# Will this change to a Trainium2 kernel pass its check?

The kernel runs 3 model parts in a row (whispd, granmoe, helium) on the 8 cores of one Trainium2 chip. It is written with Tile and Bass and kept as a source tree under src/, which a build step joins into one file. The check builds it, runs it in the instruction-level simulator with the race detector on, and compares the outputs with a reference. The source before the change passes.

## The change

~~~diff
--- a/src/common/stream.py
+++ b/src/common/stream.py
@@ -1,8 +1,7 @@
 RING = 8
-SHARED = 9
 class Load:
     def __init__(self, name, dst, src, after=(), ahead=RING):
-        self.name, self.dst, self.src, self.after, self.ahead, self.even = name, dst, src, after, ahead, ahead
+        self.name, self.dst, self.src, self.after, self.ahead = name, dst, src, after, ahead
 def slot(k, i):
     return k.sem(f"stream.{i % RING}")
 def complete(k, engine, i):
@@ -14,16 +13,7 @@
         for before in sorted({i - load.ahead, i - RING}):
             if before >= 0:
                 complete(k, k.sp, before)
-        if i >= SHARED:
-            before = i - load.even
-            k.sp.wait_op(slot(k, before), _even_only(k, 16 * (before // RING + 1)), "sem-ge")
         k.sp.dma_start(out=load.dst, in_=load.src).then_inc(slot(k, i), 16)
-def _even_only(k, count):
-    if not hasattr(k, "sp_counts"):
-        k.sp_counts, k.sp_rank = {}, k.sp.partition_id()
-    if count not in k.sp_counts:
-        k.sp_counts[count] = k.sp.snap(count - k.sp_rank % 2 * count)
-    return k.sp_counts[count]
 def need(k, engine, index, name):
     complete(k, engine, index[name])
 
--- a/src/pace.py
+++ b/src/pace.py
@@ -1,14 +1,13 @@
 STEPS = (
-    ("wo.0", 8, ()),
-    ("wg1.6", 8, (("cross.mix_t", 3), ("cross.row", 4))),
-    ("wg2.0", 8, (("mlp.part", 2),)),
-    ("wg2.2", 8, (("hand.act", 1), ("hand.dve", 1))),
+    ("wup.4", 6, (("self.dve", 9), ("self.act", 4))),
+    ("wg1.4", 6, (("cross.mix_t", 3), ("cross.row", 4))),
+    ("wd1.3", 6, (("mlp.part", 2),)),
+    ("wg2.0", 6, (("hand.act", 1), ("hand.dve", 1))),
 )
-EVEN = 6
 def set(loads):
     steps, ahead = {name: (n, after) for name, n, after in STEPS}, loads[0].ahead
     for load in loads:
         ahead, after = steps.pop(load.name, (ahead, ()))
-        load.ahead, load.even, load.after = ahead, min(ahead, EVEN), (*after, *load.after)
+        load.ahead, load.after = ahead, (*after, *load.after)
     assert not steps, steps
 
--- a/src/schedule.py
+++ b/src/schedule.py
@@ -78,17 +78,17 @@
         if i < 5:
             cross_kv.turned(k, i + 1, index)
             cross_kv.lifted(k, i + 1)
-        if i > 1:
+        if i == 1:
+            out_proj.first(k, index)
+        else:
             cross_kv.product_keys(k, i, index)
             cross_kv.keys_copied(k, i)
         cross_kv.product_values(k, i, index)
         cross_kv.values_copied(k, i)
+        if i % 2:
+            cross_kv.piece(k, i // 2)
         if i == 2:
             out_proj.seed_x(k, index)
-        if i % 2:
-            cross_kv.piece(k, i // 2)
-        if i == 1:
-            out_proj.first(k, index)
         if i == 3:
             cross_q.seed(k)
             norms.other_gains(k)
@@ -136,7 +136,7 @@
     cache.keys(k, 1, index)
     combine.gather_helium(k)
     cache.keys(k, 2, index)
-    warm.spin(k, 16, bank=4)
+    warm.spin(k, 8, bank=4)
     helium_tokens.emit(k)
     combine.scattered(k)
     settle_whispd(k)
~~~

## Review

The diff rewrites src/common/stream.py, src/pace.py and two spots in src/schedule.py, where out_proj.first moves ahead of cross_kv.product_values for i equal to 1. This read of src/schedule.py around the first hunk asks in which order the calls stand before and after that spot.

~~~text
$ cat -n src/schedule.py | sed -n '40,119p'
40	    cross_attention(k, index)
41	    feed_forward(k, index)
42	def self_attention(k, index):
43	    t = k.t
44	    wait(k, k.pe, ("consts.pool", 1), ("consts.dve", 2))
45	    warm.spin(k, 30, bank=3)
46	    norms.statistics(k, index)
47	    norms.normalize(k)
48	    cross_kv.turned(k, 0, index)
49	    cross_kv.lifted(k, 0)
50	    norms.first_gains(k)
51	    qkv.seed(k)
52	    biases.keys(k)
53	    norms.turn_in(k)
54	    cross_kv.product_keys(k, 0, index)
55	    cross_kv.keys_copied(k, 0)
56	    consts.below_keys(k, 3, 8)
57	    cross_kv.product_values(k, 0, index)
58	    cross_kv.values_copied(k, 0)
59	    qkv.queries(k, index)
60	    qkv.keys(k, index)
61	    cross_kv.turned(k, 1, index)
62	    cross_kv.lifted(k, 1)
63	    self_attn.scores(k)
64	    self_attn.maxima(k)
65	    consts.below_keys(k, 8, 12)
66	    qkv.values(k, index)
67	    self_attn.rows(k)
68	    biases.values(k)
69	    self_attn.shift(k)
70	    self_attn.mix(k)
71	    cross_kv.product_keys(k, 1, index)
72	    self_attn.turned(k)
73	    cross_kv.keys_copied(k, 1)
74	    source_tiles(k, index)
75	    out_proj.collect(k, "heads", k.t.sum_in)
76	def source_tiles(k, index):
77	    for i in range(1, 6):
78	        if i < 5:
79	            cross_kv.turned(k, i + 1, index)
80	            cross_kv.lifted(k, i + 1)
81	        if i > 1:
82	            cross_kv.product_keys(k, i, index)
83	            cross_kv.keys_copied(k, i)
84	        cross_kv.product_values(k, i, index)
85	        cross_kv.values_copied(k, i)
86	        if i == 2:
87	            out_proj.seed_x(k, index)
88	        if i % 2:
89	            cross_kv.piece(k, i // 2)
90	        if i == 1:
91	            out_proj.first(k, index)
92	        if i == 3:
93	            cross_q.seed(k)
94	            norms.other_gains(k)
95	def cross_attention(k, index):
96	    t = k.t
97	    wait(k, k.pe, ("kv.keys", 12))
98	    warm.spin(k, 24, bank=6)
99	    norms.before_cross(k)
100	    cross_q.emit(k, index)
101	    warm.spin(k, 8, bank=6)
102	    cross_attn.emit(k, index, lambda: out_proj.seed_bias(k))
103	    wait(k, k.pe, ("cross.mix_t", 3), ("cross.row", 4))
104	    out_proj.add(k, "heads2", t.sum_own2)
105	    warm.spin(k, 24, bank=3)
106	    mlp.seed(k)
107	    granmoe_tokens.gain(k)
108	    consts.emit_folds(k)
109	    cache.rotation(k)
110	    out_proj.collect(k, "heads2", t.sum_in2)
111	def feed_forward(k, index):
112	    warm.spin(k, NORM, bank=3)
113	    norms.before_mlp(k)
114	    tables.gelu(k)
115	    mlp.up(k, index)
116	    mlp.quarter(k)
117	    tables.logs(k)
118	    mlp.down(k, index)
119	    handover.scatter(k)
~~~

The lines showed that at i equal to 1 the old order is product_values, values_copied, piece(0), first, and the change puts first ahead of those three. Following the name out_proj.first from the diff, this look asks where its module and those of cross_kv functions are defined.

~~~text
$ grep -rnE '^def (first|add|collect|seed_x|seed_bias|product_values|product_keys|values_copied|keys_copied|piece|turned|lifted|mix|rows|shift|spin|complete|issue|need|wait|emit_loads)\(' src
src/common/warm.py:1:def spin(k, count, bank=7):
src/common/stream.py:8:def complete(k, engine, i):
src/common/stream.py:10:def issue(k, loads, first=0, end=None):
src/common/stream.py:27:def need(k, engine, index, name):
src/common/order.py:1:def wait(k, engine, *conditions):
src/whispd/cross_attn.py:51:def mix(k, h):
src/whispd/cross_attn.py:103:def turned(k, n):
src/whispd/cross_kv.py:15:def turned(k, i, index):
src/whispd/cross_kv.py:20:def lifted(k, i):
src/whispd/cross_kv.py:24:def product_keys(k, i, index):
src/whispd/cross_kv.py:33:def product_values(k, i, index):
src/whispd/cross_kv.py:39:def keys_copied(k, i):
src/whispd/cross_kv.py:42:def values_copied(k, i):
src/whispd/cross_kv.py:46:def piece(k, n):
src/whispd/handover.py:42:def rows(k):
src/whispd/self_attn.py:27:def rows(k):
src/whispd/self_attn.py:36:def shift(k):
src/whispd/self_attn.py:50:def mix(k):
src/whispd/self_attn.py:62:def turned(k):
src/whispd/out_proj.py:22:def add(k, name, part, signal=False):
src/whispd/out_proj.py:27:def collect(k, name, slots):
src/whispd/out_proj.py:31:def first(k, index):
src/whispd/out_proj.py:41:def seed_x(k, index):
src/whispd/out_proj.py:47:def seed_bias(k):
src/granmoe/experts.py:35:def turned(k, e):
src/helium/attend.py:42:def turned(k):
src/helium/attend.py:56:def mix(k, index):
~~~

The grep placed first at src/whispd/out_proj.py line 31 and product_values at src/whispd/cross_kv.py line 33. This read of out_proj.py asks which tiles first reads and writes, which PSUM it fills and what it waits on.

~~~text
$ cat -n src/whispd/out_proj.py | sed -n '1,60p'
1	from src.common import exchange
2	from src.common.kinds import ds
3	from src.common.matmul import chain, row
4	from src.common.order import wait
5	from src.common.stream import need
6	from src.whispd.config import B_CO, E, ROWS
7	HALVES = ((0, 0, 512), (1, 512, 768))
8	EVEN = ((2, 0, 384), (4, 384, 768))
9	PAIR, THIRD = slice(0, 2 * E), slice(2 * E, 3 * E)
10	def product(k, name, banks, weights, mixed, index, chunks=(0, 1)):
11	    w, last = getattr(k.t, weights), []
12	    for c in chunks:
13	        need(k, k.pe, index, f"{weights}.{c}")
14	    rows = (128, E)
15	    for bank, lo, hi in banks:
16	        pairs = [(mixed[0 : rows[c], c, :], w[0 : rows[c], c, lo:hi]) for c in chunks]
17	        last.append(chain(k.pe, k.ps[bank][0:ROWS, 0 : hi - lo], pairs, opens=0 in chunks))
18	    return last
19	def send(k, name, own, slots, *after):
20	    wait(k, k.pool, *after)
21	    exchange.to_half(k, name, lambda n: (slots[:, n, :], own[:]))
22	def add(k, name, part, signal=False):
23	    for bank, lo, hi in HALVES:
24	        last = chain(k.pe, k.ps[bank][0:ROWS, 0 : hi - lo], [(k.t.ident[0:ROWS, 0:ROWS], part[:, lo:hi])])
25	        if signal:
26	            last.then_inc(k.sem(name + ".pe"), 1)
27	def collect(k, name, slots):
28	    for n, bits in enumerate(exchange.OTHERS):
29	        exchange.landed(k, k.pe, f"{name}.{bits}", exchange.EACH)
30	        add(k, name, slots[:, n, :], signal=n == 2)
31	def first(k, index):
32	    t = k.t
33	    wait(k, k.pe, ("self.dve", 8), ("bias.dve", 3))
34	    for last in product(k, "heads", HALVES, "wo", t.mix_t, index):
35	        last.then_inc(k.sem("self.pe"), 1)
36	    wait(k, k.dve, ("self.pe", 8))
37	    k.dve.tensor_copy(out=t.sum_own[:, 0:512], in_=k.ps[0][0:ROWS, :]).then_inc(k.sem("self.dve"), 1)
38	    wait(k, k.act, ("self.pe", 9))
39	    k.act.copy(out=t.sum_own[:, 512:768], in_=k.ps[1][0:ROWS, 0:256]).then_inc(k.sem("self.act"), 1)
40	    send(k, "heads", t.sum_own, t.sum_in, ("self.dve", 9), ("self.act", 4))
41	def seed_x(k, index):
42	    need(k, k.pe, index, "x")
43	    wait(k, k.pe, ("vec.out", 32), ("consts.pool", 4), ("self.dve", 9), ("self.act", 4))
44	    x = k.t.x[:].rearrange("q p d -> q (p d)")
45	    for bank, lo, hi in HALVES:
46	        chain(k.pe, k.ps[bank][0:ROWS, 0 : hi - lo], [(k.t.seat[:], x[:, ds(k.at.pe_half + lo, hi - lo)])])
47	def seed_bias(k):
48	    wait(k, k.pe, ("vec.mlp", 80), ("ln_c.dve", 5), ("ln_c.act", 3))
49	    for bank, lo, hi in HALVES:
50	        row(k.pe, k.ps[bank][0:ROWS, 0 : hi - lo], k.t.ones[0:1, 0:96], k.t.rows[0:1, B_CO + lo : B_CO + hi])
51	def residual(k, name):
52	    return [(k.ps[bank][0:ROWS, 0 : hi - lo], lo, [(name + ".pe", bank + 1)]) for bank, lo, hi in HALVES]
~~~

The same grep placed the cross_kv functions in src/whispd/cross_kv.py from line 15 to line 46. This read asks which PSUM tiles, semaphores and engines product_values, values_copied and piece use, since out_proj.first moves ahead of them.

~~~text
$ cat -n src/whispd/cross_kv.py | sed -n '1,70p'
1	from src.common import exchange
2	from src.common.matmul import chain
3	from src.common.order import wait
4	from src.common.stream import need
5	from src.common.transpose import turn
6	from src.whispd import biases
7	from src.whispd.config import E, HEADS, WIDE
8	from src.whispd.qkv import pair_and_third
9	OWN = 6
10	PIECES = ((0, 2), (2, 4), (4, 6))
11	KEYS = (6, 3, 6, 5, 6, 5)
12	VALUES = (0, 2, 3, 2, 3, 2)
13	def values(t, i):
14	    return t.values_c[:, i, 0 : HEADS * WIDE].rearrange("p (h e) -> p h e", h=HEADS)
15	def turned(k, i, index):
16	    t = k.t
17	    need(k, k.pe, index, f"mem.{(0, 1, 1, 3, 3, 3)[i]}")
18	    wait(k, k.pe, ("kv.mem_t", i))
19	    turn(k.pe, [(k.pb[7][:, c * 128 : c * 128 + 128], t.mem[:, i, c:768:6]) for c in range(6)], t.ident).then_inc(k.sem("kv.turned"), 1)
20	def lifted(k, i):
21	    t = k.t
22	    wait(k, k.act, ("kv.turned", i + 1), ("kv.pv", max(i - 1, 0)))
23	    k.act.copy(out=t.mem_t[:, i % 2], in_=k.pb[7][:, 0:768].rearrange("p (c r) -> p c r", c=6)).then_inc(k.sem("kv.mem_t"), 1)
24	def product_keys(k, i, index):
25	    t, ps, mem_t = k.t, k.ps[KEYS[i]], k.t.mem_t[:, i % 2]
26	    if i == 0:
27	        need(k, k.pe, index, "wck.0")
28	        wait(k, k.pe, ("bias.dve", 2))
29	    wait(k, k.pe, ("kv.keys", max(2 * i - 2, 0)), ("kv.mem_t", i + 1))
30	    for n, (out, cols) in enumerate(pair_and_third(ps, 128)):
31	        last = chain(k.pe, out, [(t.wck[:, c, cols], mem_t[:, c, :]) for c in range(6)], opens=n == 0)
32	    last.then_inc(k.sem("kv.pk"), 1)
33	def product_values(k, i, index):
34	    t, mem_t = k.t, k.t.mem_t[:, i % 2]
35	    if i == 0:
36	        need(k, k.pe, index, "wcv.0")
37	    wait(k, k.pe, ("kv.vals", max(i - 1, 0)), ("kv.mem_t", i + 1), *((("kv.keys", 4),) if i == 2 else ()))
38	    chain(k.pe, k.ps[VALUES[i]][:, 0:192], [(mem_t[:, c, :], t.wcv[:, c, :]) for c in range(6)], opens=True).then_inc(k.sem("kv.pv"), 1)
39	def keys_copied(k, i):
40	    wait(k, k.dve, ("kv.pk", i + 1), ("bias.dve", 2))
41	    biases.keys_out(k, k.t.keys_c[0:E, i], k.ps[KEYS[i]], 0, 128, k.sem("kv.keys"))
42	def values_copied(k, i):
43	    wait(k, k.act, ("kv.pv", i + 1))
44	    by_head = k.ps[VALUES[i]][:, 0:192].rearrange("r (h e) -> r h e", h=HEADS)
45	    k.act.copy(out=values(k.t, i)[:, :, 0:E], in_=by_head).then_inc(k.sem("kv.vals"), 1)
46	def piece(k, n):
47	    t, (lo, hi) = k.t, PIECES[n]
48	    wait(k, k.pool, ("kv.keys", 2 * hi), ("kv.vals", hi))
49	    flat = lambda ap: ap.rearrange("p i h e -> p (i h e)")
50	    exchange.across_halves(k, f"kv.in{n}", [
51	        (flat(t.keys_c[0:E, OWN + lo : OWN + hi]), flat(t.keys_c[0:E, lo:hi])),
52	        tuple(t.values_c[:, a + lo : a + hi].rearrange("p i w -> p (i w)") for a in (OWN, 0)),
53	    ])
~~~

The two reads showed first filling banks 0 and 1 behind self.dve 8 and bias.dve 3, product_values(1) filling bank 2 without naming a reader of that bank, and piece(0) and send sharing the pool engine. From the names in the pace and stream hunks, this look asks where Load, pace, EVEN, SHARED and sp_rank are used.

~~~text
$ grep -rnE 'Load\(|pace|SHARED|sp_rank|sp_counts|pace\.EVEN|issue\(|ahead|mlp\.part|hand\.act|hand\.dve' src
src/pace.py:4:    ("wg2.0", 8, (("mlp.part", 2),)),
src/pace.py:5:    ("wg2.2", 8, (("hand.act", 1), ("hand.dve", 1))),
src/pace.py:9:    steps, ahead = {name: (n, after) for name, n, after in STEPS}, loads[0].ahead
src/pace.py:11:        ahead, after = steps.pop(load.name, (ahead, ()))
src/pace.py:12:        load.ahead, load.even, load.after = ahead, min(ahead, EVEN), (*after, *load.after)
src/schedule.py:1:from src import pace
src/schedule.py:15:    pace.set(every)
src/schedule.py:23:    stream.issue(k, every, 0, 1)
src/schedule.py:25:    stream.issue(k, every, 1)
src/common/arena.py:2:from types import SimpleNamespace
src/common/arena.py:21:    t = SimpleNamespace()
src/common/stream.py:2:SHARED = 9
src/common/stream.py:4:    def __init__(self, name, dst, src, after=(), ahead=RING):
src/common/stream.py:5:        self.name, self.dst, self.src, self.after, self.ahead, self.even = name, dst, src, after, ahead, ahead
src/common/stream.py:10:def issue(k, loads, first=0, end=None):
src/common/stream.py:14:        for before in sorted({i - load.ahead, i - RING}):
src/common/stream.py:17:        if i >= SHARED:
src/common/stream.py:22:    if not hasattr(k, "sp_counts"):
src/common/stream.py:23:        k.sp_counts, k.sp_rank = {}, k.sp.partition_id()
src/common/stream.py:24:    if count not in k.sp_counts:
src/common/stream.py:25:        k.sp_counts[count] = k.sp.snap(count - k.sp_rank % 2 * count)
src/common/stream.py:26:    return k.sp_counts[count]
src/common/context.py:1:from types import SimpleNamespace
src/common/context.py:17:        self.at = SimpleNamespace(
src/whispd/handover.py:20:    wait(k, k.pool, ("mlp.part", 2))
src/whispd/handover.py:39:    k.act.copy(out=t.own[:, 0:512], in_=k.ps[3][0:OWN, :]).then_inc(k.sem("hand.act"), 1)
src/whispd/handover.py:41:    k.dve.tensor_copy(out=t.own[:, 512:768], in_=k.ps[1][0:OWN, 0:256]).then_inc(k.sem("hand.dve"), 1)
src/whispd/handover.py:43:    wait(k, k.pool, ("hand.act", 1), ("hand.dve", 1), ("moe.hid", 3))
src/whispd/mlp.py:48:        k.dve.tensor_tensor(out=t.part[:, lo:hi], in0=k.ps[6 + bank][0:ROWS, 0 : hi - lo], in1=t.quarter_x[:, lo:hi], op=ADD).then_inc(k.sem("mlp.part"), 1)
src/whispd/loads.py:24:    return [Load(f"{dst}.{i}", w[:, n * i : n * i + n, :], src[:, n * i : n * i + n, :]) for i in range(pieces)]
src/whispd/loads.py:27:    return [Load(f"{dst}.0", w[:, 0, :], src[0:128, :]), Load(f"{dst}.1", w[0 : c.E, 1, :], src[128:192, :])]
src/whispd/loads.py:30:    mem = [Load(f"mem.{a}", k.t.mem[:, a:b, :], mem[:, a:b, :]) for a, b in ((0, 1), (1, 3), (3, 6))]
src/whispd/loads.py:32:    down = [Load(f"wdown.{m}", k.t.wdown[:, m, :], down[:, m, :]) for m in range(6)]
src/whispd/loads.py:34:        Load("x", k.t.x[0:96], k.ins["whispd_x"].rearrange("(p r) d -> r p d", p=2)),
src/granmoe/tokens.py:37:    wait(k, k.pe, ("moe.sq", 1), ("hand.act", 1))
src/granmoe/experts.py:16:            wait(k, k.pe, ("mlp.act", 2), ("mlp.part", 2))
src/granmoe/experts.py:45:    wait(k, k.pe, ("consts.dve", 9), ("hand.act", 1), ("hand.dve", 1))
src/granmoe/loads.py:16:                out += [Load(f"{short}{e}.{s + c}", dst[:, s + c : s + c + 2, :], rows[:, c : c + 2, :]) for c in range(0, n, 2)]
src/granmoe/loads.py:18:        out += [Load(f"wd{e}.{c}", dst[:, c, :], rows[:, c, :]) for c in range(4)]
src/helium/loads.py:16:        out += [Load(f"{name}_cache.{n}", dst[:, 8 * n : 8 * n + 8, :], src[:, 8 * n : 8 * n + 8, :], after) for n in range(3)]
(42 lines in all)
~~~

The grep showed pace.set called at line 15 of src/schedule.py and issue at lines 23 and 25, with Load built in three loads.py files and no use of sp_rank outside stream.py. It did not show load order. This read of src/whispd/loads.py asks where x, mem, wo and wup.4 stand in that list.

~~~text
$ cat -n src/whispd/loads.py | sed -n '1,60p'
1	from src.common.stream import Load
2	from src.common.vectors import as_row, by_partition
3	from src.whispd import config as c
4	GAINS = {"g_a": c.GAIN_A, "b_a": c.BIAS_A, "g_c": c.GAIN_C, "b_c": c.BIAS_C, "g_m": c.GAIN_M, "b_m": c.BIAS_M}
5	ROWS = {"b_q": c.B_Q, "b_k": c.B_K, "b_v": c.B_V, "b_ck": c.B_CK, "b_cv": c.B_CV, "b_cq": c.B_CQ, "b_co": c.B_CO, "b_up": c.B_UP, "b_down": c.B_DOWN}
6	def vector(k, name):
7	    src = k.ins["whispd_" + name]
8	    if name in GAINS:
9	        return k.t.gains_in[:, GAINS[name] : GAINS[name] + 6], by_partition(src[:], 6)
10	    return k.t.rows[0:1, ROWS[name] : ROWS[name] + src.shape[0]], as_row(src[:])
11	GROUPS = {
12	    "gain": ("g_a", "b_a"),
13	    "keys": ("b_q", "b_ck", "b_k"),
14	    "values": ("b_cv", "b_v"),
15	    "cross": ("g_c", "b_c", "b_cq"),
16	    "mlp": ("b_co", "g_m", "b_m", "b_up", "b_down"),
17	}
18	def group(k, name):
19	    return [vector(k, v) for v in GROUPS[name]]
20	def below_x(k):
21	    return [(k.t.x[96:97, i, :], as_row(k.ins["whispd_b_o"][:])) for i in range(2)]
22	def _rows(k, dst, name, pieces=1):
23	    w, src, n = getattr(k.t, dst), k.ins["whispd_" + name].rearrange("(p c) n -> p c n", c=6), 6 // pieces
24	    return [Load(f"{dst}.{i}", w[:, n * i : n * i + n, :], src[:, n * i : n * i + n, :]) for i in range(pieces)]
25	def _heads(k, dst, name):
26	    w, src = getattr(k.t, dst), k.ins["whispd_" + name]
27	    return [Load(f"{dst}.0", w[:, 0, :], src[0:128, :]), Load(f"{dst}.1", w[0 : c.E, 1, :], src[128:192, :])]
28	def weights(k):
29	    mem = k.ins["whispd_mem"].rearrange("(p i) d -> p i d", p=128)
30	    mem = [Load(f"mem.{a}", k.t.mem[:, a:b, :], mem[:, a:b, :]) for a, b in ((0, 1), (1, 3), (3, 6))]
31	    down = k.ins["whispd_w_down"].rearrange("(m p) n -> p m n", p=128)
32	    down = [Load(f"wdown.{m}", k.t.wdown[:, m, :], down[:, m, :]) for m in range(6)]
33	    return [
34	        Load("x", k.t.x[0:96], k.ins["whispd_x"].rearrange("(p r) d -> r p d", p=2)),
35	        mem[0],
36	        *_rows(k, "wck", "w_ck"),
37	        *_rows(k, "wcv", "w_cv"),
38	        *_rows(k, "wq", "w_q"),
39	        *_rows(k, "wk", "w_k"),
40	        mem[1],
41	        *_rows(k, "wv", "w_v"),
42	        mem[2],
43	        *_heads(k, "wo", "w_o"),
44	        *_rows(k, "wcq", "w_cq"),
45	        *_heads(k, "wco", "w_co"),
46	        *_rows(k, "wup", "w_up", 6),
47	        *down,
48	    ]
~~~

The grep pointed to src/common/arena.py as the place where the tiles are gathered. This read asks which byte ranges the regions there cover, above all for the tiles for wo, wup, wg1, wd1 and wg2 whose loads the pace hunk gates differently.

~~~text
$ cat -n src/common/arena.py | sed -n '1,80p'
1	import math
2	from types import SimpleNamespace
3	from concourse import mybir
4	from src.common.kinds import BF16, F32, width
5	FIRST, END = 16512, 229344
6	REGIONS = {}
7	_at = 0
8	for _name, _size in (("stream", 59904), ("experts", 98304), ("consts", 11904), ("state", 42720)):
9	    REGIONS[_name] = (_at, _size)
10	    _at += _size
11	assert FIRST + _at <= END, FIRST + _at
12	def lay(region, start, rows):
13	    out, at = [], start
14	    for name, shape, dtype in rows:
15	        size = math.prod(shape[1:]) * width(dtype)
16	        out.append((name, shape, dtype, region, at))
17	        at += -(-size // 32) * 32
18	    assert at <= REGIONS[region][1], (region, start, at)
19	    return out, at
20	def place(nc, placings):
21	    t = SimpleNamespace()
22	    for name, shape, dtype, region, at in placings:
23	        tensor = nc.alloc_sbuf_tensor_at(name, list(shape), dtype, offset=FIRST + REGIONS[region][0] + at)
24	        setattr(t, name, tensor)
25	    return t
26	def banks(psum):
27	    wide = psum[:, :].bitcast(BF16)
28	    f32 = [psum[:, 512 * b : 512 * (b + 1)] for b in range(8)]
29	    b16 = [wide[:, 1024 * b : 1024 * (b + 1)] for b in range(8)]
30	    return f32, b16
31	def slab(nc):
32	    return (
33	        nc.sbuf_tensor("slab", [128, END - FIRST], mybir.dt.uint8),
34	        nc.psum_tensor("banks", [128, 8 * 512], F32),
35	    )
~~~

The grep named src/granmoe/loads.py lines 16 and 18 as the builders of wg, wu and wd loads. This read asks which destinations those loads have and whether they carry their own after conditions independent of the pace steps.

~~~text
$ cat -n src/granmoe/loads.py | sed -n '1,40p'
1	from src.common.stream import Load
2	from src.granmoe.config import BLOCKS, EXPERTS
3	def vectors(k):
4	    gain = k.ins["granmoe_g_m"]
5	    rows = [(k.t.moe_gain_in[:, s : s + n], gain[f : f + 128 * n].rearrange("(p c) -> p c", c=n)) for s, f, n in BLOCKS]
6	    return rows + [(k.t.gates[:], k.ins["granmoe_gates"][:, :])]
7	def block(slot):
8	    return slot // 2 * 2
9	def weights(k):
10	    out = []
11	    for e in range(EXPERTS):
12	        for short, name in (("wg", "gate"), ("wu", "up")):
13	            src, dst = k.ins["granmoe_w_" + name], getattr(k.t, f"{short}{e}")
14	            for s, f, n in BLOCKS:
15	                rows = src[e, f : f + 128 * n, :].rearrange("(p c) n -> p c n", c=n)
16	                out += [Load(f"{short}{e}.{s + c}", dst[:, s + c : s + c + 2, :], rows[:, c : c + 2, :]) for c in range(0, n, 2)]
17	        rows, dst = k.ins["granmoe_w_down"][e].rearrange("(p c) n -> p c n", c=4), getattr(k.t, f"wd{e}")
18	        out += [Load(f"wd{e}.{c}", dst[:, c, :], rows[:, c, :]) for c in range(4)]
19	    return out
~~~

The lines answered that load order: x first, mem.3 ahead of wo.0, then wcq, wco, wup and wdown; arena.py gave regions but no tile offsets, and the granmoe loads carry no conditions of their own. From send and piece, which use src.common.exchange, this read asks whether their order on the pool engine carries a handshake or a shared count.

~~~text
$ cat -n src/common/exchange.py | sed -n '1,70p'
1	from src.common import routes
2	LANDED = 16
3	EACH = 8
4	WITHIN = 4 * EACH
5	ACROSS = 16
6	OTHERS = (2, 4, 6)
7	ROOT = 0
8	def meet(k):
9	    k.pool.remote_sem_update_broadcast(k.sem("meet"), k.sem("meet.left"), replica_group_size=8)
10	def gather(k, name, out, src, pattern, **sizes):
11	    return k.pool.remote_dma_broadcast_einops(out, src, k.sem(name), k.sem(name + ".left"), repeat=pattern, sizes=sizes or None)
12	def scatter(k, name, out, src, pattern, **sizes):
13	    return k.pool.remote_dma_broadcast_einops(out, src, k.sem(name), k.sem(name + ".left"), rearrange=pattern, sizes=sizes or None)
14	def within_half(k, name, out_src):
15	    for arm, rank in routes.arms(k):
16	        for to in routes.by_distance(rank, range(routes.half(rank), 8, 2)):
17	            routes.send(k, arm, to, routes.engines(rank, to), *out_src(routes.group(rank), routes.group(to)), name)
18	def to_half(k, name, out_src):
19	    for arm, rank in routes.arms(k):
20	        for n in (1, 2, 0):
21	            to = rank ^ OTHERS[n]
22	            routes.send(k, arm, to, routes.engines(rank, to), *out_src(n), f"{name}.{OTHERS[n]}", left=name)
23	def across_halves(k, name, moves):
24	    for arm, rank in routes.arms(k):
25	        for out, src in moves:
26	            routes.send(k, arm, rank ^ 1, routes.ALL, out, src, name)
27	def to_all(k, name, out_src_of_rank):
28	    for arm, rank in routes.arms(k):
29	        if move := out_src_of_rank(rank):
30	            for to in routes.by_distance(rank, range(8)):
31	                routes.send(k, arm, to, routes.engines(rank, to), *move, name)
32	def to_root(k, name, out_src_of_rank):
33	    for arm, rank in routes.arms(k):
34	        if move := out_src_of_rank(rank):
35	            routes.send(k, arm, ROOT, routes.engines(rank, ROOT), *move, name)
36	def landed(k, engine, name, count=LANDED):
37	    engine.wait_ge(k.sem(name), count)
38	def left(k, engine, *sends):
39	    for name, count in sends:
40	        engine.wait_ge(k.sem(name + ".left"), count)
41	def at_root(k, *arrivals):
42	    for _, rank in routes.arms(k):
43	        if rank == ROOT:
44	            for name, count in arrivals:
45	                landed(k, k.pool, name, count)
46	def out(k, name):
47	    k.pool.nop().then_inc(k.sem(f"out.{name}"), 1)
48	def left_by_some(k, name, count, ranks):
49	    for _, rank in routes.arms(k):
50	        if rank in ranks:
51	            left(k, k.pool, (name, count))
52	def blank_elsewhere(k, *tensors):
53	    for _, rank in routes.arms(k):
54	        for i, tensor in enumerate(tensors if rank != ROOT else ()):
55	            k.pool.wait_ge(k.sem("blank"), i)
56	            k.pool.memset(tensor[:], 0.0).then_inc(k.sem("blank"), 1)
57	            k.pool.wait_ge(k.sem("blank"), i + 1)
~~~

The exchange lines showed sends under separate names with no handshake, so an earlier send meets a peer's sum_in unguarded in these lines. From sum_in, the wait on self.dve and the weight names, this look asks where those tiles are laid and who increments self.dve, self.act and self.pe.

~~~text
$ grep -rnE '\("(sum_in|sum_own|mix_t|mem_t|mem|wo|wup|wdown|x|values_c)"|f"(wg|wd|wu)|need\(k, k.pe, index, f"\{|lay\(|ps\[2\]|"self\.(pe|dve|act)"' src
src/common/arena.py:12:def lay(region, start, rows):
src/common/plan.py:3:PLACES, END = lay("consts", 0, [
src/whispd/cross_q.py:9:    wait(k, k.pe, ("vec.cross", 48), ("self.dve", 8))
src/whispd/handover.py:28:        last = chain(k.pe, k.ps[2][:, OWN * s : OWN * s + OWN], [(t.slices[:, first : first + 127 * step + 1 : step], t.fold24[:])], opens=s == 0)
src/whispd/handover.py:31:    k.dve.tensor_copy(out=t.own_t[:].rearrange("p s j -> p (s j)"), in_=k.ps[2][:, 0 : OWN * len(CHUNKS)]).then_inc(k.sem("hand.t"), 1)
src/whispd/mlp.py:21:        need(k, k.pe, index, f"wup.{i}")
src/whispd/mlp.py:40:        need(k, k.pe, index, f"wdown.{i}")
src/whispd/plan.py:4:STREAM, _ = lay("stream", 0, [
src/whispd/plan.py:8:    ("mem", [128, 6, 768], BF16),
src/whispd/plan.py:11:    ("wo", [128, 2, 768], BF16),
src/whispd/plan.py:14:    ("wup", [128, 6, 768], BF16),
src/whispd/plan.py:15:    ("wdown", [128, 6, 768], BF16),
src/whispd/plan.py:16:    ("sum_own", [96, 768], BF16),
src/whispd/plan.py:18:    ("sum_in", [96, 3, 768], BF16),
src/whispd/plan.py:21:CONSTS, CONSTS_END = lay("consts", shared.END, [
src/whispd/plan.py:28:STATE, STATE_END = lay("state", 0, [
src/whispd/plan.py:29:    ("x", [97, 2, 768], BF16),
src/whispd/plan.py:44:    ("mix_t", [128, 2, 96], BF16),
src/whispd/plan.py:47:    ("values_c", [128, 12, 208], BF16),
src/whispd/plan.py:48:    ("mem_t", [128, 2, 6, 128], BF16),
src/whispd/plan.py:54:OVER_X, _ = lay("state", AT["x"], [("probs_c", [128, 3, 12, 96], BF16)])
src/whispd/plan.py:55:OVER_PROBS, _ = lay("state", AT["x"], [("quarter_x", [96, 768], F32)])
src/whispd/plan.py:56:OVER_KEYS, _ = lay("state", AT["keys_c"], [
src/whispd/plan.py:60:OWN, OVER_END = lay("state", AT["keys_c"] + 7680, [("own", [24, 768], BF16)])
src/whispd/plan.py:63:OVER_MEM, _ = lay("state", AT["mem_t"] + 1536, [("y0_rest", [64, 768], BF16)])
src/whispd/self_attn.py:19:        last.then_inc(k.sem("self.pe"), 1)
src/whispd/self_attn.py:22:    done, dve = k.sem("self.pe"), k.sem("self.dve")
src/whispd/self_attn.py:26:    softmax.negated_max(k.dve, t.neg[:, 2:3], ps[2][0:ROWS, 0:192]).then_inc(dve, 1)
src/whispd/self_attn.py:29:    done = k.sem("self.pe")
src/whispd/self_attn.py:30:    wait(k, pe, ("self.dve", 2))
src/whispd/self_attn.py:35:    k.act.copy(out=t.queries[E : E + 1], in_=ps[5][E : E + 1, 0:288].rearrange("e (h q) -> e h q", h=3)).then_inc(k.sem("self.act"), 1)
src/whispd/self_attn.py:38:    done = k.sem("self.pe")
src/whispd/self_attn.py:43:    wait(k, pe, ("self.act", 1))
src/whispd/self_attn.py:49:        softmax.weights(k.act, t.probs[:, j, :], ps[bank][0:ROWS, 0:288], SCALE).then_inc(k.sem("self.act"), 1)
src/whispd/self_attn.py:52:    done = k.sem("self.pe")
src/whispd/self_attn.py:55:        wait(k, pe, ("self.act", 2 + j))
src/whispd/self_attn.py:59:    wait(k, k.dve, ("self.pe", 6), ("bias.dve", 3))
src/whispd/self_attn.py:61:    softmax.divide(k.dve, t.mixed[:].rearrange("q (h e) -> q h e", h=HEADS), mixed, t.inverse[:], k.sem("self.dve"), 2, t.v_bias[0:ROWS, 1, :])
src/whispd/self_attn.py:63:    t, done = k.t, k.sem("self.pe")
src/whispd/self_attn.py:64:    wait(k, k.pe, ("self.dve", 6))
(73 lines in all)
~~~

The grep laid sum_own and sum_in in rows of one stream list beside wup and wdown, showed some incrementers of the self semaphores, but cut off before any wg2 need in experts.py. From the wg2.0 step on hand.act 1 and hand.dve 1, this look asks which weights the tensor engine needs, and when, in the earlier-named src/granmoe/experts.py.

~~~text
$ cat -n src/granmoe/experts.py | sed -n '1,70p'
1	from src.common import exchange
2	from src.common.kinds import FN, MUL, ds
3	from src.common.matmul import chain
4	from src.common.order import wait
5	from src.common.stream import need
6	from src.common.transpose import turn
7	from src.granmoe import fold, tokens
8	from src.granmoe.config import EXPERTS
9	from src.granmoe.loads import block
10	ORDERS = (tokens.ORDER, *((2, 3, 4, 5, 0, 1),) * (EXPERTS - 1))
11	def products(k, e, slots, index):
12	    t, ring, order = k.t, e % 2, ORDERS[e]
13	    seen = {(w, block(slot)) for w in ("wg", "wu") for slot in order[: order.index(slots[0])]}
14	    for slot in slots:
15	        if e == 0:
16	            wait(k, k.pe, ("mlp.act", 2), ("mlp.part", 2))
17	            tokens.ready(k, k.pe, slot)
18	        if slot == 0:
19	            wait(k, k.pe, ("moe.fd", 4 * e + 4))
20	        for w, bank, done, used in (("wg", 4, "moe.g", "moe.silu"), ("wu", 6, "moe.u", "moe.hid")):
21	            if slot == order[0] and e >= 2:
22	                wait(k, k.pe, (used, e - 1))
23	            if (w, block(slot)) not in seen:
24	                need(k, k.pe, index, f"{w}{e}.{block(slot)}")
25	                seen.add((w, block(slot)))
26	            last = k.pe.matmul(k.ps[bank + ring][:, :], lhsT=t.h_m[:, slot, 0:128], rhs=getattr(t, f"{w}{e}")[:, slot, :], start=slot == order[0], stop=slot == order[-1], skip_group_check=True)
27	            if slot == order[-1]:
28	                last.then_inc(k.sem(done), 1)
29	def hidden(k, e):
30	    t, ring = k.t, e % 2
31	    wait(k, k.act, ("moe.g", e + 1), ("moe.hid", max(e - 1, 0)), ("moe.rs", 2))
32	    k.act.activation(out=t.silu[:, ring, :], in_=k.ps[4 + ring][:, :], func=FN.Silu, scale=t.moe_rstd[:, 0:1]).then_inc(k.sem("moe.silu"), 1)
33	    wait(k, k.dve, ("moe.u", e + 1), ("moe.silu", e + 1), ("moe.t", max(e - 1, 0)), ("moe.gated", 1))
34	    k.dve.scalar_tensor_tensor(out=t.hidden[:, ring, :], in0=k.ps[6 + ring][:, :], scalar=t.gated[:, e : e + 1], in1=t.silu[:, ring, :], op0=MUL, op1=MUL).then_inc(k.sem("moe.hid"), 1)
35	def turned(k, e):
36	    t, ring = k.t, e % 2
37	    wait(k, k.pe, ("moe.hid", e + 1), ("moe.hid_t", max(e - 1, 0)))
38	    turn(k.pe, [(k.pb[2 + ring][:, 128 * c : 128 * c + 128], t.hidden[:, ring, c:512:4]) for c in range(4)], t.ident).then_inc(k.sem("moe.t"), 1)
39	    wait(k, k.dve, ("moe.t", e + 1))
40	    if e == 0:
41	        exchange.left(k, k.dve, ("slices", exchange.WITHIN))
42	    k.dve.tensor_copy(out=t.hidden_t[:, ring], in_=k.pb[2 + ring][:, 0:512].rearrange("f (c t) -> f c t", c=4)).then_inc(k.sem("moe.hid_t"), 1)
43	def residual(k):
44	    t = k.t
45	    wait(k, k.pe, ("consts.dve", 9), ("hand.act", 1), ("hand.dve", 1))
46	    place = t.strip[:, ds(k.at.pe_place, 128)]
47	    for out, lo, opens in ((k.ps[0][:, 0:512], 0, True), (k.ps[1][:, 0:256], 512, True), (k.ps[1][:, 256:512], 0, False)):
48	        chain(k.pe, out, [(place, t.own[:, lo : lo + out.shape[-1]])], opens)
49	def down(k, e, index):
50	    t = k.t
51	    wait(k, k.pe, ("moe.hid_t", e + 1))
52	    if e == 0:
53	        residual(k)
54	    for n in (0, 1):
55	        for c in range(4):
56	            if n == 0:
57	                need(k, k.pe, index, f"wd{e}.{c}")
58	            last = chain(k.pe, k.ps[n][:, :], [(t.hidden_t[:, e % 2, c, :], getattr(t, f"wd{e}")[:, c, 512 * n : 512 * n + 512])])
59	        if e == EXPERTS - 1:
60	            last.then_inc(k.sem("moe.y"), 1)
61	def emit(k, index):
62	    products(k, 0, ORDERS[0][:4], index)
63	    tokens.sums(k)
64	    products(k, 0, ORDERS[0][4:], index)
65	    hidden(k, 0)
66	    for e in range(1, EXPERTS):
67	        products(k, e, ORDERS[e][:4], index)
68	        turned(k, e - 1)
69	        products(k, e, ORDERS[e][4:], index)
70	        hidden(k, e)
~~~

The experts lines showed products(1) and products(2) needing blocks from slot 2 first, slot 0 behind moe.fd, and residual behind hand.act. They did not show who raises moe.fd. From BLOCKS, fold and the pace steps, this look asks the order of wg blocks, where the fold stands and needs pieces, and where handover and experts stand in the schedule.

~~~text
$ grep -rnE 'BLOCKS =|EXPERTS =|ORDER =|"w[gud]|fold\.|moe\.fd|need\(k, k\.(dve|pool|act)|need\(k, engine|lay\("(experts|stream)|handover\.|experts\.|every =|\*[a-z_]+\.weights|def (emit_folds|first|fold)|RANGES' src
src/pace.py:3:    ("wg1.6", 8, (("cross.mix_t", 3), ("cross.row", 4))),
src/pace.py:4:    ("wg2.0", 8, (("mlp.part", 2),)),
src/pace.py:5:    ("wg2.2", 8, (("hand.act", 1), ("hand.dve", 1))),
src/schedule.py:14:    every = loads.weights(k) + granmoe_loads.weights(k) + helium_loads.weights(k)
src/schedule.py:119:    handover.scatter(k)
src/schedule.py:120:    fold.expert(k, 0, index)
src/schedule.py:121:    handover.emit(k)
src/schedule.py:122:    fold.expert(k, 1, index)
src/schedule.py:129:    handover.rows(k)
src/schedule.py:130:    experts.emit(k, index)
src/schedule.py:156:    exchange.left_by_some(k, "y0t", 2 * within, handover.READERS)
src/schedule.py:157:    exchange.left_by_some(k, "y0", 8, handover.READERS)
src/schedule.py:158:    exchange.left_by_some(k, "y0_rest", 8, handover.OTHERS)
src/schedule.py:159:    exchange.at_root(k, ("y0", handover.ARRIVED), ("y0_rest", 24))
src/common/stream.py:27:def need(k, engine, index, name):
src/common/consts.py:29:def emit_folds(k):
src/common/prenorm.py:56:ORDER = (0, 3, 1, 4, 2, 5)
src/whispd/cross_attn.py:11:ORDER = tuple((h, j) for h in range(HEADS) for j in range(ROUNDS))
src/whispd/mlp.py:21:        need(k, k.pe, index, f"wup.{i}")
src/whispd/mlp.py:40:        need(k, k.pe, index, f"wdown.{i}")
src/whispd/plan.py:4:STREAM, _ = lay("stream", 0, [
src/whispd/plan.py:14:    ("wup", [128, 6, 768], BF16),
src/whispd/plan.py:15:    ("wdown", [128, 6, 768], BF16),
src/whispd/out_proj.py:31:def first(k, index):
src/whispd/loads.py:32:    down = [Load(f"wdown.{m}", k.t.wdown[:, m, :], down[:, m, :]) for m in range(6)]
src/whispd/loads.py:46:        *_rows(k, "wup", "w_up", 6),
src/whispd/norms.py:11:    need(k, k.dve, index, "x")
src/whispd/norms.py:15:def first_gains(k):
src/granmoe/tokens.py:7:ORDER = (0, 1, 3, 2, 4, 5)
src/granmoe/experts.py:13:    seen = {(w, block(slot)) for w in ("wg", "wu") for slot in order[: order.index(slots[0])]}
src/granmoe/experts.py:19:            wait(k, k.pe, ("moe.fd", 4 * e + 4))
src/granmoe/experts.py:20:        for w, bank, done, used in (("wg", 4, "moe.g", "moe.silu"), ("wu", 6, "moe.u", "moe.hid")):
src/granmoe/experts.py:57:                need(k, k.pe, index, f"wd{e}.{c}")
src/granmoe/experts.py:58:            last = chain(k.pe, k.ps[n][:, :], [(t.hidden_t[:, e % 2, c, :], getattr(t, f"wd{e}")[:, c, 512 * n : 512 * n + 512])])
src/granmoe/experts.py:72:            fold.expert(k, e + 1, index)
src/granmoe/config.py:3:BLOCKS = ((0, 0, 2), (2, 256, 4), (6, 768, 2))
src/granmoe/plan.py:4:EXPERTS, _ = lay("experts", 0, [(f"{n}{e}", [128, 4, 1024] if n == "wd" else [128, 8, 512], BF16) for e in range(4) for n in ("wg", "wu", "wd")])
src/granmoe/fold.py:7:    t, w = k.t, ("wg", "wu")[m]
src/granmoe/fold.py:9:    need(k, k.act, index, f"{w}{e}.{block(REPEAT)}")
src/granmoe/fold.py:10:    need(k, k.dve, index, f"{w}{e}.{block(0)}")
(47 lines in all)
~~~

The grep showed BLOCKS in order 0, 2, 6 with a four-wide middle, expert tiles laid one after another in the experts region, fold.expert(1) after handover.emit, and experts.emit after handover.rows. It did not show helium overlays or the text of routes.send and self_attn.turned. Does the changed kernel pass the check?

## Verdict

1. The change puts out_proj.first ahead of product_values(1), values_copied(1) and piece(0), moves three load gates earlier, drops the even-core wait and halves one spin.
2. Banks 0 and 1: values_copied(0) reads bank 0 on ACT, ahead of lifted(1), which raises kv.mem_t to 2. product_keys(1) waits for that on PE before first, so the moved product_values(1) guarded nothing here. It writes bank 2, now behind a stronger PE wait (self.dve 8).
3. Engine order: first's ACT and DVE copies wait on self.pe, and send waits on self.dve 9 and self.act 4; none of the waits in first names kv.pv 2 or kv.vals 2. piece(0) then waits for kv.keys 4 and kv.vals 2. No cycle appears, and the sends use different semaphores.
4. Earlier arrivals: sum_in is in the same sequential stream list as wup and wdown. Helium overlays were not read; likely they come later.
5. Loads: wo precedes wup.4, wdown precedes wd1.3, and i-6 or i-RING completion still orders each slot. Expert tiles do not overlap (plan.py:4).
6. Greatest risk, a deadlock: wg2.0 now waits for hand.act. ORDERS[2] starts at slot 2, wg2.2 was already behind hand.act, and experts.emit follows handover.emit. fold.expert(0) needs earlier loads; fold.expert(1) needs wg1 and wu1, also earlier. No cycle.
7. The text of routes.send remains unread and is weighed as open; the outcome is likely a pass.

Forecast: passes.

## The check

~~~text
tile_stack_whispd_granmoe_helium.py: 47 modules, 1774 lines
Relative error of output 0 in the simulator: 4.766e-03
Relative error of output 1 in the simulator: 5.451e-03
Relative error of output 2 in the simulator: 6.433e-03
1 passed
~~~

## What the pass rests on

The check answered that the changed kernel passes, as forecast. The new wup.4 gate waits for self.dve 9 and self.act 4, which first raises after the tensor engine has needed wo.0 and wo.1. Does the kernel still finish when that gate stands at wo.0 instead of behind both wo loads?

The gate on self.dve 9 and self.act 4 is safe because wup.4 stands behind wo.0 and wo.1 in the load list. out_proj.first needs both wo loads on PE before its two products, and its DVE and ACT copies of those products carry the increments that the gate awaits. With the gate at wo.0, SP should wait for the copies, the copies for the products and PE for the wo.0 load that SP has not issued. The kernel should deadlock in the run.

~~~diff
--- a/src/pace.py
+++ b/src/pace.py
@@ -1,5 +1,5 @@
 STEPS = (
-    ("wup.4", 6, (("self.dve", 9), ("self.act", 4))),
+    ("wo.0", 6, (("self.dve", 9), ("self.act", 4))),
     ("wg1.4", 6, (("cross.mix_t", 3), ("cross.row", 4))),
     ("wd1.3", 6, (("mlp.part", 2),)),
     ("wg2.0", 6, (("hand.act", 1), ("hand.dve", 1))),
~~~

Likely a deadlock of the run: SP should wait on self.dve or self.act before issuing wo.0, and PE on the stream semaphore of wo.0, so the simulator should stop with engines waiting for semaphores.

~~~text
tile_stack_whispd_granmoe_helium.py: 47 modules, 1774 lines
E   concourse.bass_interp.DeadlockException: Deadlock detected!
Core 6 deadlocked waiting for Sem114 (self.dve), sem=8 is_ge 9 in I-243
Core 6 deadlocked waiting for Sem114 (self.dve), sem=8 is_ge 9 in I-31302
Core 6 deadlocked waiting for Sem107 (stream.1), sem=16 is_ge 32 in I-875
Core 6 deadlocked waiting for Sem154 (self.pe), sem=7 is_ge 8 in I-881
Core 6 deadlocked waiting for Sem154 (self.pe), sem=7 is_ge 9 in I-883
(cores stuck: [0, 1, 2, 3, 4, 5, 6, 7]; every core's waits and its program are in check.log)
1 failed
~~~

## Why

In src/pace.py the changed kernel holds wup.4 until self.dve reaches 9 and self.act 4. Both counts are reached by the copies in out_proj.first, whose products need wo.0 and wo.1. Both loads stand ahead of wup.4 in src/whispd/loads.py, so this gate does not hold them back. With the gate moved to wo.0, the run deadlocked: self.dve stood at 8 for 9, self.pe at 7 for 8, and stream.1 at 16 for 32, the count for wo.0 as load 9. The runs do not isolate the earlier out_proj.first, the other gates, the removed even-core wait or the shorter spin.

In the versions that passed, no pace gate held wo.0 or wo.1 for counts that out_proj.first raises after needing them; the version with such a gate at wo.0 deadlocked.

Read before the verdict: src/schedule.py:40-119, src/whispd/out_proj.py:1-60, src/whispd/cross_kv.py:1-70, src/whispd/loads.py:1-60, src/common/arena.py:1-80, src/granmoe/loads.py:1-40, src/common/exchange.py:1-70, src/granmoe/experts.py:1-70.
